# Will this change to a Trainium2 kernel pass its check?

The kernel runs 3 model parts in a row (gemma, jetmoe, whisper) on the 8 cores of one Trainium2 chip. It is written with Tile and Bass and kept as a source tree under src/, which a build step joins into one file. The check builds it, runs it in the instruction-level simulator with the race detector on, and compares the outputs with a reference. The source before the change passes.

## The change

~~~diff
--- a/src/common/exchange.py
+++ b/src/common/exchange.py
@@ -50,9 +50,9 @@
         return arrived, inc, [dst]
     def scatter(self, dst, src, pattern, **how):
         return self.everyone(dst, src, rearrange=pattern, **how)
-    def gather(self, dst, src):
+    def gather(self, dst, src, lane=True):
         free = " ".join("abcd"[: len(src.shape) - 1])
-        return self.everyone(dst, src, repeat=f"R p {free} -> S p R {free}")
+        return self.everyone(dst, src, lane=lane, repeat=f"R p {free} -> S p R {free}")
     def announce(self, arrival):
         sem, inc, buffers = arrival
         self.cc.wait_inc(sem, inc, acquire=buffers)
--- a/src/common/norms.py
+++ b/src/common/norms.py
@@ -32,7 +32,7 @@
     k.nc.vector.tensor_scalar_add(scratch[:, 0:1], ps[:], eps)
     rsqrt_by_power(k.nc, scratch[:, 1:2], scratch[:, 0:1], k.const)
     return scratch[:, 1:2]
-def share_moments(k, exchange, halves, width, st, junk, shares, bank):
+def share_moments(k, exchange, halves, width, st, junk, shares, bank, lane=True):
     nc, tokens = k.nc, halves[0].shape[1]
     gram = k.bank(bank, [tokens, tokens + 1])
     for n, half in enumerate(halves):
@@ -46,7 +46,7 @@
     )
     total = gram[:, tokens : tokens + 1]
     nc.vector.tensor_scalar(out=st[:, 0:1], in0=total, scalar1=-1.0 / width, scalar2=None, op0=ALU.mult)
-    exchange.gather(shares, st)
+    exchange.gather(shares, st, lane)
 def shared_moments(nc, tile, shares):
     nc.vector.tensor_reduce(out=tile[:, 0:2], in_=shares.rearrange("t r c -> t c r"), axis=AX.X, op=ALU.add)
     return tile[:, 0:1]
--- a/src/common/plan.py
+++ b/src/common/plan.py
@@ -28,7 +28,7 @@
     "late": (180608, 3712),
     "keep": (184320, 23808),
 }
-DENSE = {"w": (0, 24576), "hid": (110592, 11264), "x": (65728, 16384)}
+DENSE = {"w": (0, 24576), "hid": (121856, 5120), "x": (65728, 16384)}
 WHISPER_LOADED = [(32768, 32960), (86208, 3904)]
 WHISPER = {
     "remote": (0, 32768),
@@ -53,7 +53,7 @@
 CUT_BANKS = ({"vector": 0, "scalar": 1}, {"vector": 2, "scalar": 3}, {"vector": 4, "scalar": 5})
 AHEAD_BANKS = ((6, "vector"), (7, "scalar"))
 WHISPER_BANKS = {
-    "columns": 0, "qkv_rows": 1, "qkv_gb": (5, 7), "x_own": 6,
+    "columns": 0, "qkv_rows": 1, "qkv_gb": (0, 7), "x_own": 6,
     "qk": 6, "v": 7, "qk_turned": 5, "qkc_turned": 7,
     "self_scores": (6, 5, 7), "self_P": 6, "self_mix": 5,
     "project": (5, 6), "gram": 7,
--- a/src/jetmoe/combine.py
+++ b/src/jetmoe/combine.py
@@ -35,8 +35,8 @@
     k.ex_root.root(
         lambda rank: [(k.y[ts(rank, ROWS), b, cols], k.mine[g][ts(b - 1, ROWS), :])], [k.y[:]], own=True, wait=False
     )
-def store(k, b):
+def store(k, b, cols):
     for _, rank in k.net.peers.arms([SP]):
         if not rank:
-            k.stream.store([(k.out[ts(b, P), :], k.y[:, b, :])])
+            k.stream.store([(k.out[ts(b, P), cols], k.y[:, b, cols])])
 
--- a/src/jetmoe/fallback.py
+++ b/src/jetmoe/fallback.py
@@ -7,9 +7,9 @@
 from src.common.exchange import gather_over_cores, sum_over_cores
 from src.common.matmul import accumulate, turn
 from src.common.norms import rsqrt_by_root, square_sum
-from src.common.plan import DENSE
+from src.common.plan import CUT_BANKS, DENSE
 from src.jetmoe.config import (
-    AHEAD, CAP, D, DSL, E, EPS, FIRST, ND, NEXT_D, NF, OTHERS, OWN, REST, ROWS, T, TB, WIN,
+    AHEAD, CAP, D, DSL, E, EPS, FIRST, N_BANKS, ND, NEXT_D, NF, OTHERS, OWN, REST, ROWS, T, TB, WIN,
 )
 def overflow_limits(k):
     pool, n = k.nc.gpsimd, N_CORES + 2
@@ -48,7 +48,8 @@
         self.hT = tile("hid", "hT", [P, ND, P])
         self.gates = tile("hid", "gates", [P, E])
         self.mine = tile("hid", "mine", [P, E], F32)
-        self.ps = k.ps
+        kept = CUT_BANKS[-1].values()
+        self.ps = [k.ps[i] if i in kept else k.bank(i, [P, 512]) for i in range(N_BANKS)]
         for n in ("weight", "ssq", "eps", "std", "rstd"):
             setattr(self, n, tile("hid", n, [P, 1], F32))
 def own_ranges(rank):
@@ -150,4 +151,5 @@
     move([(k.sx[OWN + b : 2 * OWN : OTHERS, :], s.x[ts(b, ROWS), :]) for b in range(OTHERS)])
     for nothing in (k.s_ahead, k.s_send, k.weigh, k.weigh_ahead):
         dve.memset(nothing[:], 0.0)
+    return total, s, rank
 
--- a/src/jetmoe/order.py
+++ b/src/jetmoe/order.py
@@ -1,5 +1,5 @@
 from src.common.arena import Space
-from src.common.base import ACTF, N_CORES
+from src.common.base import ACTF
 from src.common.exchange import Exchange
 from src.common.matmul import make_zeros
 from src.common.ordering import look_back
@@ -10,7 +10,7 @@
     turned_pairs, weigh_ahead,
 )
 from src.jetmoe.combine import collect, send_rows, store, sum_rows, turn_rows
-from src.jetmoe.config import BLOCKS_BEFORE, D, E, N_GROUPS, ND, OWN, TB
+from src.jetmoe.config import BLOCKS_BEFORE, D, N_GROUPS, ND, NEXT_D, OWN, TB
 from src.jetmoe.dispatch import (
     evacuate_gathered, gather_tile, norm_scales, slot_scales, slot_scales_prepare, sum_squares, transpose_half,
 )
@@ -112,9 +112,9 @@
     down_section(k, p)
 def send_first(k):
     k.ahead_sent = [send_ahead(k, 0, lane=False)]
-def fallback(k):
+def fallback(k, then):
     with k.tc.If(k.overflows > 0, preferred_fallthrough_block=True, label="overflow"):
-        recompute_dense(k)
+        then(*recompute_dense(k))
 def handed(k, m, tokens):
     return turned_pairs(k, m, tokens)
 def announce_ahead(k):
@@ -149,8 +149,10 @@
 def collections(k):
     parts = [lambda g=g, b=b: collect(k, g, b) for g in range(N_GROUPS) for b in range(1, TB)]
     return [*parts, lambda: collect_ahead(k)]
-def collected(k):
+def collected(k, first):
     k.ex_root.root_arrived([k.y[:]])
     look_back(k.nc, [k.y])
-    return [lambda _, b=b: store(k, b) for b in range(TB)]
+    cols = slice(0, NEXT_D) if first else slice(NEXT_D, D)
+    stores = [lambda _, b=b: store(k, b, cols) for b in range(1, TB)]
+    return stores if first else [*stores, lambda _: store(k, 0, slice(0, D))]
 
--- a/src/jetmoe/plan.py
+++ b/src/jetmoe/plan.py
@@ -39,10 +39,11 @@
     k.x_ahead = k.tile("keep", "x_ahead", [P, DSL], at=WEIGH_AT + 2 * UA * P)
     k.ahead_out = k.tile("keep", "ahead_out", [P, DSL], at=WEIGH_AT + 2 * UA * P + 2 * DSL)
     lay("hs_all", hs_all=[P, FSJ, T])
-    k.yw, at = [], 0
-    for _, n in GROUPS:
-        k.yw.append(k.tile("hs_all", f"yw{len(k.yw)}", [P, n, 2, N_CORES, 16], at=at))
-        at += n * 512
+    places = (("hs_all", 0), ("hs_all", GROUPS[0][1] * 512), ("ws", 2 * 2 * D))
+    k.yw = [
+        k.tile(region, f"yw{g}", [P, n, 2, N_CORES, 16], at=at)
+        for g, ((_, n), (region, at)) in enumerate(zip(GROUPS, places))
+    ]
     k.s_ahead = k.tile("keep", "s_ahead", [P, DSL], at=WEIGH_AT + 2 * UA * P + 4 * DSL)
     k.pair = k.tile("keep", "pair", [2 * OWN, OWN], at=WEIGH_AT + 2 * UA * P + 6 * DSL)
     k.y_recv = [k.tile("recv", f"y_recv{g}", [P, 2, group_width(g)]) for g in groups]
--- a/src/schedule.py
+++ b/src/schedule.py
@@ -18,7 +18,7 @@
         whisper.self_output(w)
         whisper.cross_attention(w)
         whisper.cross_mixing(w)
-        whisper.cross_output(w, stores=lambda: jetmoe.collected(j))
+        whisper.cross_output(w, stores=partial(jetmoe.collected, j))
 def gemma_to_jetmoe(g, j, w):
     mlp, tail = gemma.other_groups(g), gemma.output(g, first=jetmoe.D)
     run(mlp, 1)
@@ -50,8 +50,9 @@
     whisper.load(w)
     w.others = jetmoe.others(j, w.background, w.next_bank)
     jetmoe.send_first(j)
-    jetmoe.fallback(j)
+    whisper.take_input(w, j.ex, partial(jetmoe.handed, j), lambda: jetmoe.announce_ahead(j))
+    jetmoe.fallback(j, then=partial(whisper.take_again, w))
     whisper.open_exchange(w)
-    whisper.take_input(w, j.ex, partial(jetmoe.handed, j), lambda: jetmoe.announce_ahead(j))
+    whisper.fold_input(w)
     w.drips += jetmoe.collections(j)
 
--- /dev/null
+++ b/src/whisper/again.py
@@ -0,0 +1,30 @@
+import concourse.bass as bass
+from src.common.base import ALU, AX, BF16, F32, ts
+from src.common.evacuate import copy, scaled_blocks
+from src.common.matmul import turn
+from src.common.norms import square_sum
+from src.whisper.config import CW, D, NK, T
+def take_again(k, total, scratch, rank):
+    nc, s, half = k.nc, scratch, NK // 2
+    rows, x = s.w[0:T, 0:2, :].rearrange("p m d -> p (m d)").bitcast(F32)[:, 0:D], s.x[0:T, 0:D]
+    own, own16 = s.act[0:T, 0:CW], s.h[0:T, 0:CW]
+    mine = total[0:T, bass.ds(rank * CW, CW)]
+    k.stream.aside(nc.gpsimd, [(rows, total[0:T, 0:D]), (own, mine)])
+    copy(nc, "vector", x, rows)
+    for n in range(2):
+        turned = s.ps[n][:].bitcast(BF16)[:, 0 : half * T].rearrange("p (a t) -> p a t", a=half)
+        turn(nc, [turned[:, a, :] for a in range(half)], [x[:, n * half + a :: NK] for a in range(half)], k.const.ident)
+        scaled_blocks(nc, "vector", k.X0[:, ts(n, half), :], turned, k.lnA[:, ts(n, half), 0])
+    moments = s.act[0:T, 0:2]
+    copy(nc, "vector", own16, own)
+    nc.vector.tensor_reduce(out=moments[:, 0:1], in_=x, axis=AX.X, op=ALU.add)
+    square_sum(nc, s.junk[0:T, 0:D], x, moments[:, 1:2])
+    nc.vector.memset(k.ST0[:], 0.0)
+    for n, scale in enumerate((-1.0 / D, 1.0 / D)):
+        nc.vector.tensor_scalar(
+            out=k.ST0[:, 0, n : n + 1], in0=moments[:, n : n + 1], scalar1=scale, scalar2=None, op0=ALU.mult
+        )
+    turned = s.ps[0][0 : CW // 2, :].bitcast(BF16)[:, 0 : 2 * T].rearrange("q (m t) -> q m t", m=2)
+    turn(nc, [turned[:, m, :] for m in range(2)], [own16[:, m::2] for m in range(2)], k.const.ident)
+    copy(nc, "vector", k.xb[:], turned)
+
--- a/src/whisper/mlp.py
+++ b/src/whisper/mlp.py
@@ -20,7 +20,7 @@
     turn(nc, [pt[:, m, :] for m in range(2)], [k.x2f[:, m, :] for m in range(2)], k.const.ident32)
     k.res3 = k.tile("work", "res3", [T, CW], F32)
     nc.vector.tensor_copy(k.res3[:].rearrange("t (q m) -> t m q", m=2), pt[:])
-def mlp(k, beside):
+def mlp(k):
     nc = k.nc
     ups = [k.bank("up", [P, T], turn=m) for m in range(NM)]
     dn = [k.bank("down", [P, n, T], turn=b) for b, n in enumerate((5, 3, 2))]
@@ -57,7 +57,6 @@
     var = variance(nc, st, EPS)
     rstd = k.tile("work", "ln3_rstd", [T, 1], F32)[:]
     rsqrt_by_power(nc, rstd, var, k.const)
-    beside()
     rest_of_mean()
     spread(0)
     up(2)
--- a/src/whisper/order.py
+++ b/src/whisper/order.py
@@ -16,6 +16,7 @@
 from src.whisper.loads import load_input, load_k, load_last, load_late, load_next, own_gain
 from src.whisper.mlp import exchange_partials, final_residual, fold_up, gather_output, mlp, reduce_columns
 from src.whisper.plan import input_tiles, remote_tiles
+from src.whisper.again import take_again
 from src.whisper.project import co_projection, input_columns, o_projection, residual
 from src.whisper.self_attn import (
     evacuate_qk, evacuate_v, fold_qkv, gather_mixC, gather_mixO, project_qkv, self_mix, self_mix_transpose, self_scores,
@@ -43,28 +44,24 @@
 def open_exchange(k):
     k.ex = Exchange(k.net, [tile[:] for tile in k.remote], sends=19, lanes=1, stream="whisper", tally=True)
 def take_input(k, exchange, summands, announce):
+    x = input_columns(k, exchange, summands, announce)
+    run(x, 1)
+    k.lnA, out = feature_columns(k, k.rowsA, k.early_tile, "lnA", "columns")
+    out()
+    run(x)
+def fold_input(k):
     others = k.others
     k.nc.scalar.preload_act_table_set("natural_log_exp_and_others")
-    k.lnA, out = feature_columns(k, k.rowsA, k.early_tile, "lnA", "columns")
-    out()
     load_k(k, k.mark["columns"])
     constants(k)
+    for i in range(3):
+        fold_qkv(k, i)
+    k.fold_qkv.split()
     others["turn0"]()
-    fold_qkv(k, 0)
-    x = input_columns(k, exchange, summands, announce)
-    run(x, 1)
+    others["cut2"]()
     k.background.settle()
-    fold_qkv(k, 1)
-    run(x)
     others["send_shared"]()
     others["send0"]()
-    fold_qkv(k, 2)
-    k.fold_qkv.split()
-    others["cut2"]()
-    others["turn1"]()
-    others["turn2"]()
-    k.background.settle()
-    more_constants(k)
 def self_attention(k):
     run, others = k.background.run, k.others
     project_qkv(k, 0)
@@ -73,9 +70,11 @@
     spread_qkv(k)
     evacuate_qk(k)
     swap_c(k)
-    others["send1"]()
     project_qkv(k, 2)
     self_transposes(k)
+    others["turn1"]()
+    k.background.settle()
+    others["send1"]()
     run("T00 T01")
     self_scores(k, 0)
     self_scores(k, 1)
@@ -87,7 +86,6 @@
     run("T11")
     self_mix(k, (0, 1))
     gather_mixO(k)
-    others["send2"]()
     run("T20 K10")
     self_transposes_c(k)
     run("K11 T21")
@@ -98,9 +96,13 @@
     run("K21")
     self_mix(k, (2,))
     gather_mixC(k)
+    others["turn2"]()
     others["turn_rest"]()
+    k.background.settle()
     others["open_root"]()
+    others["send2"]()
     others["send_rest"]()
+    more_constants(k)
 def self_output(k):
     run = k.background.run
     row_tables(k)
@@ -127,6 +129,7 @@
     cross_q(k)
     swap_cq(k)
     others["add0"]()
+    others["add1"]()
     cross_q_tiles(k)
     bg.settle()
     k.kv_banks[:] = KV_BANKS_BESIDE_SCORES
@@ -140,11 +143,13 @@
     run("V11")
     bg.settle()
     swap_v(k, 0, 2)
-    drip(k, 3)
+    drip(k, 2)
     value(k, 2)
+    drip(k, 2)
     cross_softmax(k, 1)
     k.nc.scalar.preload_act_table_set("gelu_apprx_tanh_and_others")
     value(k, 3)
+    drip(k, 2)
     value(k, 4)
     cross_norm(k, 0)
     value(k, 5)
@@ -163,18 +168,21 @@
 def cross_output(k, stores):
     warm, others = partial(keep_warm, k), k.others
     fold_up(k, (0, 1, 2))
-    for name in ("add1", "add2", "add_ahead"):
+    for name in ("add2", "add_ahead"):
         others[name]()
     k.background.settle()
     co_projection(k, lambda: warm(2, 3))
     fold_up(k, (3, 4))
     load_last(k, k.mark["x2s"])
+    k.background.loads += stores(True)
+    k.background.load_rest(k.mark["x2s"])
+    drip(k, 4)
+    assert not k.drips
     final_residual(k)
     warm(4, 6)
-    mlp(k, lambda: drip(k, 7))
-    assert not k.drips
+    mlp(k)
     exchange_partials(k)
-    k.background.loads += stores()
+    k.background.loads += stores(False)
     k.background.load_rest(k.mark["y3"])
     k.ex.settle()
     warm(6, 5)
--- a/src/whisper/project.py
+++ b/src/whisper/project.py
@@ -16,12 +16,12 @@
     add(there[1], 1, last=True)
     half, raw = (k.early_tile(f"x0{n}", [CW // 2, 2, T]) for n in "hr")
     scaled_blocks(nc, "vector", half[:], ps[:], k.own_g[:])
-    gather_x(exchange, half, k.X0)
+    gather_x(exchange, half, k.X0, lane=False)
     copy(nc, "vector", raw[:], ps[:])
     k.xb = k.early_tile("xb", [CW // 2, 2, T], F32)
     yield
     st, k.junk = k.early_tile("x0_st", [T, 2], F32), k.tile("work", "junk", [T, T], F32)
-    share_moments(k, exchange, [raw[:, m, :] for m in range(2)], D, st[:], k.junk[:], k.ST0[:], "gram")
+    share_moments(k, exchange, [raw[:, m, :] for m in range(2)], D, st[:], k.junk[:], k.ST0[:], "gram", lane=False)
     copy(nc, "scalar", k.xb[:], raw[:])
 def residual(k, res, bias, gain, name, more=None):
     nc = k.nc
@@ -73,9 +73,9 @@
     for m in range(2):
         nc.vector.tensor_tensor(out=full[:, m, :], in0=yps[m][:], in1=final_res[:, m, :], op=ALU.add)
     return full
-def gather_x(exchange, half, dst):
+def gather_x(exchange, half, dst, lane=True):
     exchange.everyone(
         dst[:].rearrange("p (a m) t -> p a (m t)", m=2), half[:].rearrange("q m t -> q (m t)"),
-        repeat="R (s a) f -> S (R s) a f", sizes=dict(s=16, a=5),
+        repeat="R (s a) f -> S (R s) a f", sizes=dict(s=16, a=5), lane=lane,
     )
 
~~~

## Review

The diff puts yw2 at region ws, offset 2*2*D, and shrinks hid in DENSE. Where do the regions of src/common/plan.py lie in bytes, and which of them overlap?

~~~text
$ cat -n src/common/plan.py | sed -n '1,75p'
1	from src.common.arena import check_apart
2	CONST = (210688, 1568)
3	GEMMA = {
4	    "h2": (0, 18432),
5	    "hid0": (18432, 18432),
6	    "hid1": (36864, 18432),
7	    "hid2": (55296, 18432),
8	    "hid3": (73728, 18432),
9	    "wo": (92160, 9216),
10	    "wr": (101376, 9216),
11	    "w0": (110592, 24576),
12	    "w1": (135168, 24576),
13	    "w2": (159744, 24576),
14	    "keep": (184320, 26368),
15	}
16	GEMMA_Y = (162176, 18432)
17	JETMOE = {
18	    "ring": (0, 90112),
19	    "hs_all": (90112, 11264),
20	    "mine1": (105472, 1024),
21	    "mine0": (159744, 1536),
22	    "xT": (110592, 16384),
23	    "recv": (126976, 8192),
24	    "rows": (135168, 8064),
25	    "ws": (143232, 11264),
26	    "early": (154496, 5248),
27	    "x": (162176, 18432),
28	    "late": (180608, 3712),
29	    "keep": (184320, 23808),
30	}
31	DENSE = {"w": (0, 24576), "hid": (110592, 11264), "x": (65728, 16384)}
32	WHISPER_LOADED = [(32768, 32960), (86208, 3904)]
33	WHISPER = {
34	    "remote": (0, 32768),
35	    "first": (32768, 57344),
36	    "memT": (90112, 15360),
37	    "late": (106496, 28672),
38	    "wide": (143232, 15744),
39	    "work": (180608, 22080),
40	    "x": (208128, 2560),
41	    "gain": (212256, 32),
42	}
43	WHISPER_EARLY = {"early": (110592, 16384)}
44	GEMMA_BANKS = {
45	    "xT": (0, 1, 6), "rot": 7, "k": 2, "v": 3, "q": (4, 5),
46	    "scores": 6, "turned": 1, "mix": 7,
47	    "gain": (2, 3), "y": (2, 3), "row_y": 1, "row_x": 1, "sum_y": 0, "sum_x": 6, "x1T": 0, "r2": 6,
48	    "w_gate": (4, 2), "w_up": (5, 3),
49	    "w_gate_piped": (0, 2, 4), "w_up_piped": (1, 3, 5),
50	    "y2": (6, 5), "row_z": (0, 0, 0, 1), "sum_z": (7, 2, 7, 0),
51	}
52	DOWN_BANKS = ((0, 3), (3, 3), (6, 3), (9, 1), (10, 3), (13, 3))
53	CUT_BANKS = ({"vector": 0, "scalar": 1}, {"vector": 2, "scalar": 3}, {"vector": 4, "scalar": 5})
54	AHEAD_BANKS = ((6, "vector"), (7, "scalar"))
55	WHISPER_BANKS = {
56	    "columns": 0, "qkv_rows": 1, "qkv_gb": (5, 7), "x_own": 6,
57	    "qk": 6, "v": 7, "qk_turned": 5, "qkc_turned": 7,
58	    "self_scores": (6, 5, 7), "self_P": 6, "self_mix": 5,
59	    "project": (5, 6), "gram": 7,
60	    "memT": (0, 1),
61	    "cq_rows": 0, "cq_gb": 5, "cq": 7, "cq_turned": 7, "cqc": 5,
62	    "scores": (0, 3), "P": (0, 1, 3, 4), "norm": 0, "mix": 2, "mix_c": 5,
63	    "up_gb": 4, "x2_turned": 7, "up": (0, 1, 2, 3, 4), "ln3": 6, "down": (7, 5, 0), "reduce": 4,
64	}
65	KV_BANKS = [2, 3, 4]
66	KV_BANKS_BESIDE_SCORES = [6, 7]
67	check_apart([JETMOE[r] for r in ("ws", "early", "late")], [GEMMA[r] for r in ("hid0", "h2", "wo")])
68	check_apart([WHISPER["x"], *WHISPER_LOADED], DENSE.values())
69	check_apart([JETMOE[r] for r in ("mine0", "mine1")], [*DENSE.values(), *(WHISPER[r] for r in WHISPER)])
70	check_apart([JETMOE[r] for r in ("x", "ws", "rows", "keep", "recv", "early", "hs_all")], DENSE.values())
71	check_apart([JETMOE["x"]], [WHISPER[r] for r in WHISPER])
72	check_apart([JETMOE[r] for r in ("x", "ws", "rows", "keep", "recv", "early")], WHISPER_EARLY.values())
73	assert GEMMA_Y == JETMOE["x"]
~~~

The diff passes lane through gather to everyone. How does src/common/exchange.py use lane, and what semaphores does a send take with lane true or false?

~~~text
$ cat -n src/common/exchange.py | sed -n '1,80p'
1	import concourse.bass as bass
2	from concourse.kernels.custom_comms import collective
3	from src.common.base import ALL, ALU, N_CORES
4	from src.common.peers import Peers
5	RING = 51
6	EVERY_ENGINE = 16
7	class Net:
8	    def __init__(self, tc):
9	        self.tc, self.nc, self.peers, self.opened = tc, tc.nc, Peers(tc), 0
10	    def block(self, buffers, slots, stream):
11	        n = slots if self.opened else RING
12	        self.opened += 1
13	        return self.tc.collective(replica_groups=ALL, shared_outs=list(buffers), sems=n, stream=stream)
14	class Exchange:
15	    def __init__(self, net, buffers, sends, lanes, stream=None, tally=False):
16	        self.tc, self.nc, self.peers = net.tc, net.nc, net.peers
17	        self.block = net.block(buffers, sends + lanes, stream)
18	        self.cc = self.block.__enter__()
19	        slots = list(self.cc.sems)[-(sends + lanes) :]
20	        self.arrivals, self.lanes, self.tally = slots[:sends], slots[sends:], tally
21	        self.unread = []
22	        self.to_root = []
23	        self.at_root = []
24	    def _lane(self, wanted=True):
25	        if not wanted:
26	            return None
27	        lane = self.lanes.pop(0)
28	        self.lanes.append(lane)
29	        while not self.tally and any(u[0] is lane for u in self.unread):
30	            self._settle_oldest()
31	        return lane
32	    def _close(self):
33	        if self.block is not None:
34	            self.block.__exit__(None, None, None)
35	            self.block = None
36	    def _sent(self, lane, count, sources):
37	        self._close()
38	        if lane is not None:
39	            self.unread.append((lane, count, sources))
40	    @property
41	    def last_send(self):
42	        return self.cc.last_trigger
43	    def everyone(self, dst, src, announce=True, lane=True, **pattern):
44	        arrived, lane = self.arrivals.pop(0), self._lane(lane)
45	        how = {} if lane is None else {"local_sem": lane}
46	        inc = self.cc.remote_dma_broadcast_einops(dst, src, remote_sem=arrived, **how, **pattern)
47	        self._sent(lane, self.nc.gpsimd.remote_dma_broadcast_local_sem_inc, [src])
48	        if announce:
49	            self.announce((arrived, inc, [dst]))
50	        return arrived, inc, [dst]
51	    def scatter(self, dst, src, pattern, **how):
52	        return self.everyone(dst, src, rearrange=pattern, **how)
53	    def gather(self, dst, src):
54	        free = " ".join("abcd"[: len(src.shape) - 1])
55	        return self.everyone(dst, src, repeat=f"R p {free} -> S p R {free}")
56	    def announce(self, arrival):
57	        sem, inc, buffers = arrival
58	        self.cc.wait_inc(sem, inc, acquire=buffers)
59	    def _transfer(self, to, mask, pieces, arrived):
60	        pieces = [([src], [bass.Dst(dst, rid=to.rid, pnc=to.pnc, write_sem=arrived.sem)]) for dst, src in pieces]
61	        return bass.RemoteDMATransfer(dma_engine_mask=mask, pieces=pieces, alu_op=bass.HOSTGEN_ALU_COPY)
62	    def pair(self, moves):
63	        arrived, lane = self.arrivals.pop(0), self._lane()
64	        share = EVERY_ENGINE // len(moves(0))
65	        for arm, rank in self.peers.arms():
66	            transfers = []
67	            for n, (flip, pieces) in enumerate(moves(rank % 2)):
68	                to, mask = self.peers.reach(arm, rank ^ flip)
69	                mine = sum(1 << e for e in range(n * share, (n + 1) * share))
70	                assert mask & mine == mine, (arm.logical, mask)
71	                transfers.append(self._transfer(to, mine, pieces, arrived))
72	            self.cc.remote_dma_fused(transfers, local_sem=lane)
73	        every = [piece for parity in range(2) for _, pieces in moves(parity) for piece in pieces]
74	        self._sent(lane, EVERY_ENGINE, [src for _, src in every])
75	        self.announce((arrived, EVERY_ENGINE, [dst for dst, _ in every]))
76	    def route(self, moves, engines, buffers, lane=True):
77	        arrived, lane = self.arrivals.pop(0), self._lane(lane)
78	        how = {} if lane is None else {"local_sem": lane}
79	        for arm, rank in self.peers.arms():
80	            free, transfers = (1 << EVERY_ENGINE) - 1, []
~~~

The lists and the diff show DENSE w at 0 to 24576 over WHISPER remote at 0 to 32768, and DENSE hid at 121856 to 126976 inside WHISPER_EARLY; a send without lane passes no local_sem and skips unread. Hazards to decide: shared bytes of X0, ST0, early tiles and yw2, and banks. How does the rest of exchange.py settle and close, and what does root_arrived wait on?

~~~text
$ cat -n src/common/exchange.py | sed -n '80,136p'
80	            free, transfers = (1 << EVERY_ENGINE) - 1, []
81	            routes = [(*self.peers.reach(arm, receiver), receiver, pieces) for receiver, pieces in moves(rank)]
82	            for to, mask, receiver, pieces in sorted(routes, key=lambda r: r[1].bit_count()):
83	                mine = [e for e in range(EVERY_ENGINE) if mask & free & 1 << e][: engines[rank, receiver]]
84	                assert len(mine) == engines[rank, receiver], (arm.logical, receiver)
85	                mine = sum(1 << e for e in mine)
86	                free &= ~mine
87	                transfers.append(self._transfer(to, mine, pieces, arrived))
88	            self.cc.remote_dma_fused(transfers, **how)
89	        (total,) = {sum(n for (r, _), n in engines.items() if r == rank) for rank in range(N_CORES)}
90	        assert {sum(n for (_, r), n in engines.items() if r == rank) for rank in range(N_CORES)} == {total}
91	        self._sent(lane, total, [src for rank in range(N_CORES) for _, pieces in moves(rank) for _, src in pieces])
92	        return arrived, total, buffers
93	    def root(self, pieces, buffers, lane=True, own=False, wait=True):
94	        arrived, lane = self.arrivals.pop(0), self._lane(lane)
95	        if lane is not None:
96	            self.to_root.append((lane, [src for _, src in pieces(0)]))
97	        for arm, rank in self.peers.arms():
98	            to, mask = self.peers.reach(arm, 0)
99	            if rank or own:
100	                how = {} if lane is None else {"local_sem": lane}
101	                self.cc.remote_dma_fused([self._transfer(to, mask, pieces(rank), arrived)], **how)
102	            if not rank and wait:
103	                self._wait_at_root(arrived, own, mask, buffers)
104	        self._close()
105	        if not wait:
106	            self.at_root.append((arrived, own))
107	    def _wait_at_root(self, arrived, own, mask, buffers):
108	        increments = self.peers.root_increments + own * mask.bit_count()
109	        self.cc.wait_inc(arrived, increments, acquire=list(buffers))
110	    def root_arrived(self, buffers):
111	        for arm, rank in self.peers.arms():
112	            mask = self.peers.reach(arm, 0)[1]
113	            sent = [s for s, (_, own) in zip(self.to_root, self.at_root) if rank or own]
114	            for lane in {id(lane): lane for lane, _ in sent}.values():
115	                sources = [sources for other, sources in sent if other is lane]
116	                count = len(sources) * mask.bit_count()
117	                self.cc.wait_inc(lane, count, acquire_for_writing=sum(sources, []), block_collective=True)
118	            for arrived, own in () if rank else self.at_root:
119	                self._wait_at_root(arrived, own, mask, buffers)
120	        self.at_root, self.to_root = [], []
121	    def _settle_oldest(self):
122	        lane, count, sources = self.unread.pop(0)
123	        self.cc.wait_inc(lane, count, acquire_for_writing=sources, block_collective=True)
124	    def release(self, tile):
125	        while any(src.tensor.name == tile[:].tensor.name for u in self.unread for src in u[2]):
126	            self._settle_oldest()
127	    def settle(self):
128	        if self.tally and self.unread:
129	            sources = [src for u in self.unread for src in u[2]]
130	            self.unread = [(self.unread[0][0], sum(u[1] for u in self.unread), sources)]
131	        while self.unread:
132	            self._settle_oldest()
133	def sum_over_cores(tc, part, total):
134	    collective(tc, "AllReduce", ALU.add, ALL, ins=[part], outs=[total])
135	def gather_over_cores(tc, part, every):
136	    collective(tc, "AllGather", ALU.bypass, ALL, ins=[part], outs=[every])
~~~

The diff has input_columns run before the fallback. Which tiles does src/whisper/project.py allocate in input_columns, on which banks does it work, and which of its tiles does a lane-less send read?

~~~text
$ cat -n src/whisper/project.py | sed -n '1,80p'
1	from src.common.base import ALU, F32
2	from src.common.evacuate import copy, scaled, scaled_blocks, shifted
3	from src.common.matmul import accumulate
4	from src.common.norms import share_moments
5	from src.whisper.config import CW, D, NC, T
6	def input_columns(k, exchange, summands, announce):
7	    nc = k.nc
8	    here, there = zip(*(summands(m, T) for m in range(2)))
9	    ps = k.bank("x_own", [CW // 2, 2, T])
10	    def add(pairs, m, first=False, last=False):
11	        accumulate(nc, ps[:, m, :], pairs, start=first, stop=last, skip_group_check=True)
12	    add(here[0], 0, first=True)
13	    add(here[1], 1)
14	    announce()
15	    add(there[0], 0, last=True)
16	    add(there[1], 1, last=True)
17	    half, raw = (k.early_tile(f"x0{n}", [CW // 2, 2, T]) for n in "hr")
18	    scaled_blocks(nc, "vector", half[:], ps[:], k.own_g[:])
19	    gather_x(exchange, half, k.X0)
20	    copy(nc, "vector", raw[:], ps[:])
21	    k.xb = k.early_tile("xb", [CW // 2, 2, T], F32)
22	    yield
23	    st, k.junk = k.early_tile("x0_st", [T, 2], F32), k.tile("work", "junk", [T, T], F32)
24	    share_moments(k, exchange, [raw[:, m, :] for m in range(2)], D, st[:], k.junk[:], k.ST0[:], "gram")
25	    copy(nc, "scalar", k.xb[:], raw[:])
26	def residual(k, res, bias, gain, name, more=None):
27	    nc = k.nc
28	    scaled_res = k.tile("work", name + "_g", [80, 2, T], F32)
29	    for m in range(2):
30	        shifted(nc, "vector", res[:, m, :], res[:, m, :], k.own[:, m, bias : bias + 1])
31	        scaled(nc, "vector", scaled_res[:, m, :], res[:, m, :], k.own[:, m, gain : gain + 1])
32	    final = res
33	    if more is not None:
34	        final = k.tile("work", name + "_f", [80, 2, T], F32)
35	        for m in range(2):
36	            shifted(nc, "vector", final[:, m, :], res[:, m, :], k.own[:, m, more : more + 1])
37	    return res, scaled_res, k.own[:, :, gain], final
38	def o_projection(k, waiting, meanwhile):
39	    tiles = [(k.w_oO[:, r, :], k.MO[:, r, :]) for r in range(NC)]
40	    tiles += [(k.w_oC[:, q, :], k.MC[:, q, :]) for q in range(2)]
41	    k.x1f = project_columns(k, tiles, NC, k.res1, "x1", k.X1, k.ST1, waiting, meanwhile)
42	def co_projection(k, meanwhile):
43	    tiles = [(k.w_coO[:, r, :], k.CO[:, r, :]) for r in range(NC)]
44	    tiles += [
45	        (k.w_coC[:, i, :], k.CM[:, 2 * i : 2 * i + 2, :].rearrange("p r t -> p (r t)")) for i in range(4)
46	    ]
47	    k.x2f = project_columns(k, tiles, NC, k.res2, "x2", k.X2, k.ST2, lambda: None, meanwhile)
48	def project_columns(k, tiles, split, res, name, X, ST, waiting, meanwhile):
49	    nc = k.nc
50	    full_res, scaled_res, gain, final_res = res
51	    yps = [k.bank("project", [80, T], turn=m) for m in range(2)]
52	    half = k.tile("work", name + "h", [80, 2, T])
53	    for m in range(2):
54	        first = accumulate(nc, yps[m][:], [(w[:, m::2], act) for w, act in tiles[:split]], stop=False)
55	    k.mark.setdefault("o", first)
56	    waiting()
57	    for m in range(2):
58	        accumulate(nc, yps[m][:], [(w[:, m::2], act) for w, act in tiles[split:]], start=False)
59	    for m in range(2):
60	        nc.vector.scalar_tensor_tensor(
61	            out=half[:, m, :], in0=yps[m][:], scalar=gain[:, m : m + 1], in1=scaled_res[:, m, :],
62	            op0=ALU.mult, op1=ALU.add,
63	        )
64	    gather_x(k.ex, half, X)
65	    raw = k.tile("work", name + "r", [80, 2, T])
66	    for m in range(2):
67	        nc.vector.tensor_tensor(out=raw[:, m, :], in0=yps[m][:], in1=full_res[:, m, :], op=ALU.add)
68	    meanwhile()
69	    st = k.tile("work", name + "_st", [T, 2], F32)
70	    share_moments(k, k.ex, [raw[:, m, :] for m in range(2)], D, st[:], k.junk[:], ST[:], "gram")
71	    k.mark[name + "s"] = k.ex.last_send
72	    full = k.tile("work", name + "f", [80, 2, T], F32)
73	    for m in range(2):
74	        nc.vector.tensor_tensor(out=full[:, m, :], in0=yps[m][:], in1=final_res[:, m, :], op=ALU.add)
75	    return full
76	def gather_x(exchange, half, dst):
77	    exchange.everyone(
78	        dst[:].rearrange("p (a m) t -> p a (m t)", m=2), half[:].rearrange("q m t -> q (m t)"),
79	        repeat="R (s a) f -> S (R s) a f", sizes=dict(s=16, a=5),
80	    )
~~~

The diff takes the lane from the sends into X0 and ST0. Where do X0 and ST0 lie?

~~~text
$ cat -n src/whisper/plan.py | sed -n '1,15p'
1	from src.common.base import F32, P
2	from src.whisper.config import CW, HF, NC, NF, NK, T, TC
3	def input_tiles(k):
4	    k.space.lay(k, "x", X0=[P, NK, T])
5	    k.space.lay(k, "x", F32, ST0=[T, NC, 2])
6	    return [k.X0[:], k.ST0[:]]
7	def remote_tiles(k):
8	    shapes = dict(
9	        qkc_in=[T, 2, 32], cqc=[T, 64], MO=[P, NC, T], MC=[P, 2, T], X1=[P, NK, T], kx=[P, HF], kcr=[P, HF],
10	        vr=[P, NF, 192], vo=[P, NF, 128], CO=[P, NC, T], CM=[64, NC, TC], X2=[P, NK, T], Y3=[P, NK * T],
11	        OUT=[T, NC, CW],
12	    )
13	    k.space.lay(k, "remote", **shapes)
14	    k.space.lay(k, "remote", F32, ST1=[T, NC, 2], ST2=[T, NC, 2])
15	    return [getattr(k, name) for name in (*shapes, "ST1", "ST2")]
~~~

The diff moves yw2 to ws at offset 2*2*D. What does src/jetmoe/plan.py place in ws and hs_all?

~~~text
$ cat -n src/jetmoe/plan.py | sed -n '1,67p'
1	from functools import partial
2	from src.common.base import F32, N_CORES, P
3	from src.common.sections import Signals
4	from src.common.stream import Ring
5	from src.jetmoe.config import (
6	    AHEAD, CAP, D, DSL, E, FIRST, FSJ, FSL, group_width, GROUPS, N_BANKS, N_GROUPS, ND, NEXT_D, NF, OWN, PIECE, REST, RING,
7	    STRIDE, T, TB, UA,
8	)
9	MINE2 = 16384
10	AHEAD_AT = 1920
11	KEEP_JUNK = 16384
12	RECV_AT = 18368
13	WEIGH_AT = 20832
14	def place_tiles(k):
15	    lay, groups = partial(k.space.lay, k), range(N_GROUPS)
16	    lay("xT", xT=[P, ND, T])
17	    lay("ws", ws=[P, 2, ND, FSL])
18	    k.free("xT", "ws")
19	    lay("x", F32, sg=[P, NF, CAP])
20	    k.free("x")
21	    lay("x", y=[P, TB, D])
22	    lay("xT", hid=[P, NF, CAP])
23	    k.y_send = [k.tile("ws", f"y_send{g}", [P, 2, group_width(g)]) for g in groups]
24	    lay("rows", hT=[P, ND, CAP], hsT=[P, 2, T], hs_last=[P, FSL])
25	    lay("keep", wsd=[P, FSJ, DSL])
26	    lay("keep", F32, sg_s=[P, FSL], sg_last=[P, FSL])
27	    lay("keep", hs=(2, [P, FSL]), s_send=[P, TB, DSL], sx=[P, D])
28	    k.junk = k.tile("keep", "junk", [P, D], at=KEEP_JUNK)
29	    lay("early", gates=[P, TB, E])
30	    k.ring = Ring(k.tc, [k.tile("ring", f"ring{i}", [P, PIECE]) for i in range(RING)])
31	    at = AHEAD_AT
32	    k.ahead_cut = k.tile("rows", "ahead_cut", [P, ND, AHEAD], at=at)
33	    at += 2 * ND * AHEAD
34	    k.ahead_send = [k.tile("rows", "ahead0", [AHEAD, NEXT_D], at=at)]
35	    k.ahead_send += [k.tile("rows", "ahead1", [AHEAD, D - NEXT_D], at=at + 2 * NEXT_D)]
36	    k.ahead_recv = [k.tile("keep", "ahead_recv0", [P, UA, FIRST], at=RECV_AT)]
37	    k.ahead_recv += [k.tile("keep", "ahead_recv1", [P, UA, REST], at=RECV_AT + 2 * UA * FIRST)]
38	    k.weigh_ahead = k.tile("keep", "weigh_ahead", [P, UA, P], at=WEIGH_AT)
39	    k.x_ahead = k.tile("keep", "x_ahead", [P, DSL], at=WEIGH_AT + 2 * UA * P)
40	    k.ahead_out = k.tile("keep", "ahead_out", [P, DSL], at=WEIGH_AT + 2 * UA * P + 2 * DSL)
41	    lay("hs_all", hs_all=[P, FSJ, T])
42	    k.yw, at = [], 0
43	    for _, n in GROUPS:
44	        k.yw.append(k.tile("hs_all", f"yw{len(k.yw)}", [P, n, 2, N_CORES, 16], at=at))
45	        at += n * 512
46	    k.s_ahead = k.tile("keep", "s_ahead", [P, DSL], at=WEIGH_AT + 2 * UA * P + 4 * DSL)
47	    k.pair = k.tile("keep", "pair", [2 * OWN, OWN], at=WEIGH_AT + 2 * UA * P + 6 * DSL)
48	    k.y_recv = [k.tile("recv", f"y_recv{g}", [P, 2, group_width(g)]) for g in groups]
49	    k.mine = [
50	        k.tile(region, f"mine{g}", [OWN, group_width(g)], at=at)
51	        for g, (region, at) in enumerate((("mine0", 0), ("mine1", 0), ("x", MINE2)))
52	    ]
53	    k.ps = [k.bank(i, [P, 512]) for i in range(N_BANKS)]
54	    k.pipe = Pipeline(k)
55	def block_place(bank, slot):
56	    return bank[:, slot * STRIDE : slot * STRIDE + CAP]
57	def bank_view(bank, n, at=0, width=CAP):
58	    return bank[:, 0 : n * STRIDE].rearrange("p (a s) -> p a s", s=STRIDE)[:, :, at : at + width]
59	class Pipeline(Signals):
60	    def __init__(self, k):
61	        super().__init__()
62	        alloc = k.tc.alloc_semaphore
63	        for name in ("blocks", "gated", "upped", "filled", "taken", "ahead_turned"):
64	            setattr(self, name, alloc(name))
65	        self.full, self.ahead_cut = ([alloc(f"{n}{g}") for g in range(N_GROUPS - 1)] for n in ("full", "ahead_cut"))
66	        steps = k.sections.listed("step", 6 + N_GROUPS - 1)
67	        self.started, self.tile3, self.summed, self.sent, self.spent, self.ahead, *self.cut = steps
~~~

Whisper's X0 and ST0 lie in region x at 208128 to 210688, outside the three DENSE ranges. The change keeps only banks 4 and 5 as k.ps in the fallback. In src/jetmoe/order.py, what do the parts named turn, cut, send, open_root, add and collect do, and what do they wait for?

~~~text
$ cat -n src/jetmoe/order.py | sed -n '76,155p'
76	    for b in (2, 3):
77	        sum_squares(k, b)
78	    for h in range(2):
79	        transpose_half(k, 3, h, "vector")
80	    norm_scales(k, 1)
81	def connect(k, more):
82	    remote = [k.hs_all, k.s_ahead, *k.ahead_recv, *k.y_recv]
83	    remote = [k.sx[0:OWN, :], *(tile[:] for tile in remote), *more]
84	    k.ex = Exchange(k.net, remote, sends=2 + 2 + len(k.ahead_recv) + N_GROUPS + len(more), lanes=4)
85	def before_routed(k):
86	    shared_products(k, 0)
87	    hs = [shared_activate(k, 0)]
88	    shared_products(k, 1)
89	    slot_scales_prepare(k)
90	    slot_scales(k)
91	    hs.append(shared_activate(k, 1))
92	    evacuate_gathered(k, (ND - 1,))
93	    shared_products(k, 2)
94	    shared_turn(k, 0, hs[0])
95	    evacuate_gathered(k, range(0, 4))
96	    shared_turn(k, 1, hs[1])
97	    hs.append(shared_activate(k, 2))
98	    evacuate_gathered(k, range(4, BLOCKS_BEFORE))
99	    shared_products(k, 3)
100	    shared_turn(k, 2, hs[2])
101	def routed(k):
102	    p = k.pipe
103	    keep_own_rows(k)
104	    gate_section(k, p)
105	    sent = shared_gather_send(k)
106	    load_window_starts(k)
107	    up_start_section(k, p)
108	    for arrival in sent:
109	        k.ex.announce(arrival)
110	    up_section(k, p)
111	    k.ex.announce(send_shared(k))
112	    down_section(k, p)
113	def send_first(k):
114	    k.ahead_sent = [send_ahead(k, 0, lane=False)]
115	def fallback(k):
116	    with k.tc.If(k.overflows > 0, preferred_fallthrough_block=True, label="overflow"):
117	        recompute_dense(k)
118	def handed(k, m, tokens):
119	    return turned_pairs(k, m, tokens)
120	def announce_ahead(k):
121	    k.ex.announce(k.ahead_sent[0])
122	def open_root(k):
123	    k.ex_root = Exchange(k.net, [k.y[:]], sends=N_GROUPS * (TB - 1) + 1, lanes=1, stream="root")
124	def others(k, background, bank):
125	    steps, rows = {}, {}
126	    def send_rest():
127	        background.settle()
128	        k.ahead_sent.append(send_ahead(k, 1, lane=True))
129	    def send(g):
130	        background.settle()
131	        rows[g] = send_rows(k, g)
132	    def send_shared_rows():
133	        rows["shared"] = shared_rows_exchange(k)
134	    def add(g):
135	        if g == 0:
136	            k.ex.announce(rows["shared"])
137	        k.ex.announce(rows[g])
138	        background.play(sum_rows(k, g, bank))
139	    def add_ahead():
140	        k.ex.announce(k.ahead_sent[1])
141	        background.play(sum_ahead(k, bank))
142	    for g in range(N_GROUPS):
143	        steps[f"turn{g}"] = lambda g=g: background.play(turn_rows(k, g, bank))
144	        steps[f"send{g}"], steps[f"add{g}"] = (lambda g=g: send(g)), (lambda g=g: add(g))
145	    steps["cut2"] = lambda: cut_last(k)
146	    steps["turn_rest"] = lambda: background.play([turn_rest(k, bank)])
147	    steps.update(send_rest=send_rest, send_shared=send_shared_rows, add_ahead=add_ahead, done=k.ex.settle)
148	    return dict(steps, open_root=lambda: open_root(k))
149	def collections(k):
150	    parts = [lambda g=g, b=b: collect(k, g, b) for g in range(N_GROUPS) for b in range(1, TB)]
151	    return [*parts, lambda: collect_ahead(k)]
152	def collected(k):
153	    k.ex_root.root_arrived([k.y[:]])
154	    look_back(k.nc, [k.y])
155	    return [lambda _, b=b: store(k, b) for b in range(TB)]
~~~

GROUPS decides which columns the first six collects carry and whether yw2 fits in ws behind y_send. What are GROUPS, NEXT_D and TB in src/jetmoe/config.py?

~~~text
$ cat -n src/jetmoe/config.py | sed -n '1,55p'
1	from src.common.base import cut, EIGHT, N_CORES, P
2	T = 512
3	TB = T // P
4	D = 2048
5	NEXT_D = 1280
6	ND = D // P
7	E = 8
8	F = 2816
9	NF = F // P
10	FS = 1408
11	FSL = FS // N_CORES
12	FSA, FSB = P, FSL - P
13	EPS = 1e-5
14	FIRST, REST = NEXT_D // N_CORES, (D - NEXT_D) // N_CORES
15	AHEAD = 64
16	UA = AHEAD // 16
17	OTHERS = TB - 1
18	ROWS = P // N_CORES
19	OWN = OTHERS * ROWS
20	CAP = 168
21	WIN = 32
22	STRIDE = 170
23	PER_BANK = 3
24	N_BANKS = 8
25	UNIT = 2048
26	PIECE = 2 * UNIT
27	N_PIECES = ND * F // PIECE
28	BLOCKS_PER_PIECE = PIECE // P
29	RING = 11
30	UP_START = 10
31	BLOCKS_BEFORE = 11
32	GROUPS = ((0, 6), (6, 4), (10, 6))
33	N_GROUPS = len(GROUPS)
34	DOWN = (
35	    [(r, 2, 0, 16) for r in range(0, 12, 2)]
36	    + [(r, min(3, NF - r), 0, 10) for r in range(12, NF, 3)]
37	    + [(12, 5, 10, 6), (17, 5, 10, 6)]
38	)
39	SPENT_FROM = len(DOWN) - RING
40	RING_PARTS = (0, 2, 6, RING, 2 * N_PIECES + len(DOWN))
41	BESIDE = dict(dmas=4, flight=6)
42	COMPLETE = (9, 9, 11)
43	CUT_TIME = (8, 10)
44	FSJ = FSL // 16
45	DSL = D // N_CORES
46	def group_columns(g):
47	    first, n = GROUPS[g]
48	    return slice(first * P, (first + n) * P)
49	def group_width(g):
50	    return GROUPS[g][1] * P
51	def input_shard_spec():
52	    return {
53	        **cut("w_gate w_up w_down", EIGHT, None, None),
54	        **cut("w_sg w_su w_sd", None, EIGHT),
55	    }
~~~

Sends without a lane name no local_sem, so exchange.py does not settle them. How do the libraries treat a missing local_sem?

~~~text
$ grep -rnE 'acquire_for_writing|block_collective|local_sem is None|local_sem:' lib/concourse
(library or docs, not printed)
~~~

The printed GROUPS (6, 4, 6 blocks of 128) make NEXT_D 1280 equal groups 0 and 1, and y_send plus yw2 take 8192 + 3072 = 11264 bytes of ws. The grep pointed to lib/concourse/tile.py lines 607 to 806. What does wait_inc require of sends and waits?

~~~text
$ cat -n lib/concourse/tile.py | sed -n '604,683p'
(library or docs, not printed)
~~~

The grep pointed to lib/concourse/tile.py lines 733 to 806 for wait_inc itself. With the change, root_arrived waits twice on one lane inside arms; how does wait_inc count a slot?

~~~text
$ cat -n lib/concourse/tile.py | sed -n '728,807p'
(library or docs, not printed)
~~~

The tile.py lines say that Tile picks one of a small set of DMA completion semaphores for a send without local_sem, while everything sent on a local_sem slot needs an executed wait before the next REBASE. The cut of the last group writes yw2, which moves to ws, and the down section names the tiles it holds. What do cut_last and the down section of src/jetmoe/down.py hold and write?

~~~text
$ cat -n src/jetmoe/down.py | sed -n '18,92p'
18	def down_order(n):
19	    _, rows, col, cols = DOWN[n]
20	    groups = [GROUPS[g] for g in range(N_GROUPS) if COMPLETE[g] == n]
21	    spans = [range(first - col, first - col + count) for first, count in groups] or [range(cols)]
22	    return [(a, c) for span in spans for a in range(rows) for c in span]
23	def down_pieces(k, p, pieces, between=()):
24	    between, count = dict(between), 0
25	    seen = 0
26	    for n in pieces:
27	        row, _, col, cols = DOWN[n]
28	        piece = k.ring.take(k.nc.tensor, 2 * N_PIECES + n)
29	        order = down_order(n)
30	        ends = {sum(GROUPS[g]) - 1: p.full[g] for g in range(N_GROUPS - 1) if COMPLETE[g] == n}
31	        for a, c in order:
32	            fb, blk = row + a, col + c
33	            need = max(down_place(blk)[0], fb // PER_BANK) + 1
34	            if n <= COMPLETE[0] and need > seen:
35	                k.nc.tensor.wait_ge(p.upped, need)
36	                seen = need
37	            between.pop(count, lambda: None)()
38	            count += 1
39	            mm = down_matmul(k, piece[:, ts(a * cols + c, P)], fb, blk)
40	            sems = [ends[blk]] if fb == NF - 1 and blk in ends else []
41	            done = [p.spent] if n >= SPENT_FROM else [p.spent, k.ring.freed]
42	            p.signal(mm, *(sems + done * ((a, c) == order[-1])))
43	def cut_ahead(k, p, g, name):
44	    nc, b = k.nc, CUT_BANKS[g][name]
45	    at, n = DOWN_BANKS[b]
46	    return copy(nc, name, k.ahead_cut[:, at : at + n, :], bank_view(k.ps[b], n, width=AHEAD))
47	def turn_ahead(k, p, g):
48	    nc, (first, n) = k.nc, GROUPS[g]
49	    nc.tensor.wait_ge(p.ahead_cut[g], len(CUT_BANKS[g]))
50	    rows = k.ps[AHEAD_BANKS[g][0]][0:AHEAD, :].bitcast(BF16)
51	    blocks = [k.ahead_cut[:, first + a, :] for a in range(n)]
52	    turn(nc, [rows[:, ts(a, P)] for a in range(n)], blocks, k.const.ident, raises=(p, [p.ahead_turned]))
53	def copy_ahead(k, p, g, name):
54	    nc, (first, n), (b, engine) = k.nc, GROUPS[g], AHEAD_BANKS[g]
55	    if name == engine:
56	        getattr(nc, name).wait_ge(p.ahead_turned, g + 1)
57	        dst = k.ahead_send[0][:, first * P : (first + n) * P]
58	        copy(nc, name, dst, k.ps[b][0:AHEAD, :].bitcast(BF16)[:, 0 : n * P]).then_inc(p.ahead, 1)
59	def cut_windows(k, g, name):
60	    nc, b = k.nc, CUT_BANKS[g][name]
61	    at, n = DOWN_BANKS[b]
62	    for c in range(N_CORES):
63	        src = bank_view(k.ps[b], n)[:, :, bass.ds(k.start_of[c], WIN)].rearrange("p a (u r) -> p a u r", u=2)
64	        dst = k.yw[g][:, at - GROUPS[g][0] : at - GROUPS[g][0] + n, :, c, :]
65	        last = copy(nc, name, dst, src)
66	    return last
67	def cut_last(k):
68	    for name in ("vector", "scalar"):
69	        cut_ahead(k, k.pipe, N_GROUPS - 1, name)
70	        cut_windows(k, N_GROUPS - 1, name)
71	def cut_done(k, p):
72	    cut = len(CUT_BANKS[0])
73	    done = {(p.cut[g], cut): [k.yw[g], *(k.ps[b] for b in CUT_BANKS[g].values())] for g in range(N_GROUPS - 1)}
74	    done[p.cut[N_GROUPS - 2], cut] += [k.ahead_cut, k.const.ident]
75	    done[p.ahead, len(AHEAD_BANKS)] = [k.ahead_send[0], *(k.ps[b] for b, _ in AHEAD_BANKS)]
76	    for n in range(SPENT_FROM, len(DOWN)):
77	        done[p.spent, n + 1] = k.ring.holding(2 * N_PIECES + n, 2 * N_PIECES + n)
78	    done[p.spent, len(DOWN)] += [k.hid, *(k.ps[b] for b in CUT_BANKS[N_GROUPS - 1].values())]
79	    return done
80	def down_section(k, p):
81	    with k.sections.timed("down", cut_done(k, p)):
82	        down_pieces(k, p, range(0, COMPLETE[0] + 1))
83	        turns = {at: lambda g=g: turn_ahead(k, p, g) for g, at in enumerate(CUT_TIME)}
84	        down_pieces(k, p, range(COMPLETE[0] + 1, len(DOWN)), turns)
85	        for name in ("vector", "scalar"):
86	            for g in (0, 1):
87	                getattr(k.nc, name).wait_ge(p.full[g], 1)
88	                cut_ahead(k, p, g, name).then_inc(p.ahead_cut[g], 1)
89	            for g in (0, 1):
90	                copy_ahead(k, p, g, name)
91	            for g in (0, 1):
92	                cut_windows(k, g, name).then_inc(p.cut[g], 1)
~~~

down.py showed cut_last on vector and scalar copying the banks of CUT_BANKS[2], 4 and 5, into yw2, while cut_done lists yw0 and yw1, of the yw tiles, for the down section. No hazard was found to fire; the peers, look_back, collect_ahead and the cross_output body were not read beyond the diff. Does the check of the changed kernel agree?

## Verdict

1. take_input now precedes the overflow branch; take_again rewrites X0, ST0 and xb inside it. X0 and ST0 lie at 208128 to 210688, outside DENSE. The early tiles start at 110592; lnA, x0h, x0r, xb and x0_st stay below hid at 121856.
2. The X0 and ST0 sends lose local_sem. tile.py says Tile then picks a DMA completion semaphore for them; the executed wait that it asks for before the next REBASE concerns what was sent on a local_sem slot. That hazard is closed.
3. Banks: columns 0, x_own 6 and gram 7 replace k.ps there, so the fallback takes new tiles; 4 and 5 stay for cut_last. That hazard is closed for take_input.
4. yw2 leaves hs_all: y_send takes 8192 bytes of ws and yw2 3072, which fills 11264. memT overlaps yw0 and yw1, but turn1 precedes T00.
5. Root: six collects cover groups 0 and 1, 1280 columns, equal to NEXT_D. Each root_arrived executes its lane wait before the lane is used again. Later sends write other bytes of y. That risk weighs most; collect_ahead and look_back were not read, so it stays slightly open but likely harmless.

Forecast: passes.

## The check

~~~text
tile_stack_gemma_jetmoe_whisper.py: 53 modules, 3383 lines
Relative error of output 0 in the simulator: 7.891e-03
Relative error of output 1 in the simulator: 8.938e-03
Relative error of output 2 in the simulator: 9.925e-03
1 passed
~~~

## What the pass rests on

The check passed, with relative errors of 7.891e-03, 8.938e-03 and 9.925e-03. The buffer choice for yw2 is a candidate, because memT starts at 90112 like hs_all and turn2 now comes after T00. Which bytes of memT do the T units of src/whisper/cross_kv.py write?

~~~text
$ cat -n src/whisper/cross_kv.py | sed -n '8,60p'
8	def conflicts(pending, name):
9	    return pending[0] == "T" and name[0] != "T" and pending[1] == name[1]
10	def kv_units(k):
11	    nc = k.nc
12	    k.space.lay(k, "memT", memT=[P, NK, HF])
13	    k.space.lay(k, "remote", kn=[P, 2 * HF], kco=[P, HF], vn=[P, NF, 320])
14	    k.space.lay(k, "remote", F32, b_ckf=[P, 3])
15	    k.kv_banks = list(KV_BANKS)
16	    def bank():
17	        k.kv_banks.append(k.kv_banks.pop(0))
18	        return k.kv_banks[-1]
19	    k.next_bank = bank
20	    def frames(f):
21	        return slice(128 * f, 128 * f + 128)
22	    def transpose(f, half):
23	        def unit():
24	            pt = k.bank("memT", [P, 5, 128], BF16, turn=half)
25	            blocks = [k.mem[f][:, 5 * half + a :: NK] for a in range(5)]
26	            k.last = turn(nc, [pt[:, a, :] for a in range(5)], blocks, k.const.ident)
27	            dst = k.memT[:, 5 * half : 5 * half + 5, frames(f)]
28	            return lambda: copy(nc, "scalar" if half or f in ON_ACT else "vector", dst, pt[:])
29	        return unit
30	    def k_heads(f, n):
31	        cell = {}
32	        dst, bias = k.kn[:, HF * n + 128 * f : HF * n + 128 * f + 128], k.b_ckf[:, n : n + 1]
33	        cols = slice(192 * n, 192 * n + 128)
34	        def multiply(half):
35	            pairs = [(k.w_ck[half][:, a, cols], k.memT[:, 5 * half + a, frames(f)]) for a in range(5)]
36	            k.last = accumulate(nc, cell["ps"][:], pairs, start=half == 0, stop=half == 1)
37	        def first():
38	            cell["ps"] = k.bank(bank(), [P, 128])
39	            multiply(0)
40	        def second():
41	            multiply(1)
42	            return lambda: shifted(nc, "scalar" if n or f in ON_ACT else "vector", dst, cell["ps"][:], bias)
43	        def whole():
44	            first()
45	            return second()
46	        return first, second, whole
47	    def k_middle(f):
48	        def unit():
49	            ps = k.bank(bank(), [P, 128])
50	            for a in range(NK):
51	                for b in range(2):
52	                    nc.tensor.matmul(
53	                        ps[ts(b, 64), :], lhsT=k.w_ck[a // 5][:, a % 5, 128:192], rhs=k.memT[:, a, frames(f + b)],
54	                        start=a == 0, stop=a == NK - 1,
55	                    )
56	            def out():
57	                for b in range(2):
58	                    shifted(nc, "scalar", k.kco[0:64, frames(f + b)], ps[ts(b, 64), :], k.b_ckf[ts(b, 64), 2:3])
59	            return out
60	        return unit
~~~

The tiles are put at a fixed offset. How do the libraries treat two tiles at overlapping fixed offsets: by release of slots, or by bytes at each access?

~~~text
$ grep -rnE 'potentially conflicting|offset=.*overlap|overlap.*offset|waiting for tile slot' lib/concourse
(nothing)
~~~

cross_kv.py showed that T00 and T01 copy memT planes 0 to 4 and 5 to 9; the grep over lib found no such message text, so release by slot or by byte was not shown. The bytes meet if yw2 goes back to hs_all. Does the check notice that?

The place of yw2 in ws guards its slot rows from cut_last until turn2 transposes them, which the change delays until after T00 and T01. At its old place, hs_all plus 5120 bytes, yw2 spans 5120 to 8192 over memT, which starts at 90112 too. With 15360 / (10 * 2) = 768 columns, a memT plane takes 1536 bytes, so T00 writes 256 bytes from 4 * 1536 = 6144, inside yw2. turn2 should then read memT's bytes, likely caught as a bad read.

~~~diff
--- a/src/jetmoe/plan.py
+++ b/src/jetmoe/plan.py
@@ -39,7 +39,7 @@
     k.x_ahead = k.tile("keep", "x_ahead", [P, DSL], at=WEIGH_AT + 2 * UA * P)
     k.ahead_out = k.tile("keep", "ahead_out", [P, DSL], at=WEIGH_AT + 2 * UA * P + 2 * DSL)
     lay("hs_all", hs_all=[P, FSJ, T])
-    places = (("hs_all", 0), ("hs_all", GROUPS[0][1] * 512), ("ws", 2 * 2 * D))
+    places = (("hs_all", 0), ("hs_all", GROUPS[0][1] * 512), ("hs_all", (GROUPS[0][1] + GROUPS[1][1]) * 512))
     k.yw = [
         k.tile(region, f"yw{g}", [P, n, 2, N_CORES, 16], at=at)
         for g, ((_, n), (region, at)) in enumerate(zip(GROUPS, places))
~~~

The check should fail with a bad read: the transposes of turn2 should read yw2 bytes last written through whisper_memT, likely reported as potentially conflicting; a build refusal over tile slots is the less likely outcome.

~~~text
tile_stack_gemma_jetmoe_whisper.py: 53 modules, 3383 lines
E   concourse.bass_interp.DeadlockException: Deadlock detected!
E   Tile whisper_w_coO_7255 (needed by I-12557, InstRemoteWaitInc from src/common/sections.py:27) is waiting for a slot of tag 'offset=143232 bytes=2560 bufs=1 align_bytes=32' of pool 'sbuf' (bufs=1); live tiles on the bytes of that tag's free slots: jetmoe_y_send0_3529.
E   Tile whisper_memT_7315 (needed by I-7942, InstTensorCopy from src/common/evacuate.py:4) is waiting for a slot of tag 'offset=90112 bytes=15360 bufs=1 align_bytes=32' of pool 'sbuf' (bufs=1); live tiles on the bytes of that tag's free slots: jetmoe_yw2_3566.
E   If tiles on the same bytes must be live at the same time, give one of them other bytes, for example with offset= or a larger ring window.
Core 0 deadlocked waiting for tile slot whisper_w_coO_7255 (space=SB, bytes=327680, tag=Some("offset=143232 bytes=2560 bufs=1 align_bytes=32_sbuf_95")) in I-12557
Core 0 deadlocked waiting for tile slot whisper_memT_7315 (space=SB, bytes=1966080, tag=Some("offset=90112 bytes=15360 bufs=1 align_bytes=32_sbuf_95")) in I-7942
Core 0 deadlocked waiting for tile slot whisper_memT_7315 (space=SB, bytes=1966080, tag=Some("offset=90112 bytes=15360 bufs=1 align_bytes=32_sbuf_95")) in I-7967
(cores stuck: [0]; every core's waits and its program are in check.log)
1 failed
~~~

## Why

In src/jetmoe/plan.py the change moves yw2 from hs_all to ws; in src/whisper/order.py it moves turn2, which reads yw2, from before T00 to after T21. T00 and T01 copy into memT, which starts at 90112 like hs_all. With yw2 back in hs_all and turn2 left late, Tile's scheduler stopped at the build: copies into memT waited for a slot while yw2 was live on those bytes. That run bears out yw2's place; the runs do not isolate the reported w_coO wait, the lane-less sends, the banks or the split stores.

The try's forecast slipped in letting memT overwrite yw2 before turn2; the copies were left waiting for their slot.

Here yw2 on memT's bytes held with turn2 before T00 and failed with turn2 after T21, while yw2 in ws held with turn2 after T21.

Read before the verdict: src/common/plan.py:1-75, src/common/exchange.py:1-80, src/common/exchange.py:80-136, src/whisper/project.py:1-80, src/whisper/plan.py:1-15, src/jetmoe/plan.py:1-67, src/jetmoe/order.py:76-155, src/jetmoe/config.py:1-55, lib/concourse/tile.py:604-683, lib/concourse/tile.py:728-807, src/jetmoe/down.py:18-92.
